# Will this change to a Trainium2 kernel pass its check?

The kernel runs 3 model parts in a row (tinystar, lstm, stablelm) on the 8 cores of one Trainium2 chip. It is written with Tile and Bass and kept as a source tree under src/, which a build step joins into one file. The check builds it, runs it in the instruction-level simulator with the race detector on, and compares the outputs with a reference. The source before the change passes.

## The change

~~~diff
--- a/src/stablelm/config.py
+++ b/src/stablelm/config.py
@@ -10,5 +10,5 @@
 PIECES = 16
 PER = SEQS // PIECES
 KEYS_BY = (("t1.att", 3), ("t1.up", 7), ("t1.down", 12), ("hand", 16))
-VALUES_BY = (("qkv", 4), ("scores", 12), ("values", 16))
+VALUES_BY = (("qkv", 12), ("scores", 14), ("values", 16))
 
~~~

## Review

The change moves two entries of VALUES_BY in config.py: qkv from 4 to 12 and scores from 12 to 14. This search asks where VALUES_BY, KEYS_BY, PIECES and PER are read in the source tree.

~~~text
$ grep -rnE 'VALUES_BY|KEYS_BY|PIECES|\bPER\b' src
src/tinystar/config.py:10:PIECES = 6
src/tinystar/config.py:11:DOWN_BLOCKS = HB // PIECES
src/tinystar/plan.py:38:        out += [Region(f"t.wup{l}.{i}", c.HIDDEN * 2, *up[l]) for i in range(c.PIECES)]
src/tinystar/plan.py:39:        out += [Region(f"t.wdown{l}.{i}", c.DOWN_BLOCKS * c.WIDTH * 2, *down[l]) for i in range(c.PIECES)]
src/tinystar/load.py:58:        for i in range(c.PIECES):
src/tinystar/load.py:64:        for i in range(c.PIECES):
src/stablelm/config.py:10:PIECES = 16
src/stablelm/config.py:11:PER = SEQS // PIECES
src/stablelm/config.py:12:KEYS_BY = (("t1.att", 3), ("t1.up", 7), ("t1.down", 12), ("hand", 16))
src/stablelm/config.py:13:VALUES_BY = (("qkv", 4), ("scores", 12), ("values", 16))
src/stablelm/layer.py:68:        while len(self.values) < dict(c.VALUES_BY)[stage]:
src/stablelm/plan.py:4:    piece = c.PER * 256 * 2
src/stablelm/plan.py:35:    out += [Region(f"s.k{i}", piece, since(c.KEYS_BY, i), "scores") for i in range(c.PIECES)]
src/stablelm/plan.py:36:    out += [Region(f"s.v{i}", piece, since(c.VALUES_BY, i), "values") for i in range(c.PIECES)]
src/stablelm/attend.py:14:                lhs = keys[b // c.PER][:, b % c.PER, blk * P : (blk + 1) * P]
src/stablelm/attend.py:76:                v = vs[b // c.PER][:, b % c.PER, blk * P : (blk + 1) * P]
src/stablelm/load.py:33:    tile = env.arena.tile(name, [P, c.PER, 256], BF16)
src/stablelm/load.py:34:    rows = past[i * c.PER : (i + 1) * c.PER].rearrange("b h s e -> b (h s e)").rearrange("b (p f) -> p b f", p=P)
src/stablelm/load.py:41:        while len(self.pieces) < dict(c.KEYS_BY)[stage]:
src/stablelm/load.py:48:        for i in range(c.PIECES):
src/stablelm/load.py:49:            for n in range(0, c.PER, 4):
~~~

VALUES_BY is read at layer.py line 68 and plan.py line 36, KEYS_BY at load.py line 41 and plan.py line 35. This read asks how plan.py turns the table into live spans, and which other regions it places beside s.v.

~~~text
$ cat -n src/stablelm/plan.py | sed -n '1,80p'
1	from src.common.arena import Region
2	from src.stablelm import config as c
3	def regions():
4	    piece = c.PER * 256 * 2
5	    out = [
6	        Region("s.wqkv", c.KB * 3 * c.SHARD * 2, "hand", "early"),
7	        Region("s.wo", c.KB * c.SHARD * 2, "values", "end"),
8	        Region("s.rows", 3 * c.SHARD * 2, "begin", "qkv"),
9	        Region("s.stack", 128 * 2, "begin", "begin"),
10	        Region("s.cols", 32 * 4, "begin", "qkv"),
11	        Region("s.turn", 2 * c.TURN * 4, "begin", "qkv"),
12	        Region("s.x", c.WIDTH * 2, "early", "end"),
13	        Region("s.hat", c.HALF * 2, "qkv", "qkv"),
14	        Region("s.h", c.KB * c.SEQS * 2, "qkv", "qkv"),
15	        Region("s.qk", 2 * c.SHARD * 4, "qkv", "qkv"),
16	        Region("s.prod", c.SHARD * 4, "qkv", "qkv"),
17	        Region("s.by0", 2 * 128 * 4, "qkv", "qkv"),
18	        Region("s.by1", 2 * 128 * 4, "qkv", "qkv"),
19	        Region("s.val", c.SHARD * 4, "qkv", "values"),
20	        Region("s.qdup", 2 * c.SHARD * 2, "qkv", "qkv"),
21	        Region("s.qz", c.SEQS * 8 * 2, "hand", "scores"),
22	        Region("s.pz", c.SEQS * 16 * 2, "scores", "values"),
23	        Region("s.sc", c.RES * c.SEQS * 4, "scores", "scores"),
24	        Region("s.e", c.RES * c.SEQS * 4, "scores", "values"),
25	        Region("s.p", c.RES * c.SEQS * 2, "scores", "values"),
26	        Region("s.new", c.SHARD * 4, "values", "values"),
27	        Region("s.half", c.HEADS * c.SEQS * 4, "values", "values"),
28	        Region("s.odd", c.HEADS * c.SEQS * 4, "values", "values"),
29	        Region("s.mix", 2 * c.SEQS * 2, "values", "values"),
30	        Region("s.all", 16 * c.SEQS * 2, "t1.up", "end"),
31	        Region("s.y", c.SHARD * 2, "values", "end"),
32	        Region("s.res", c.SHARD * 2, "qkv", "end"),
33	    ]
34	    since = lambda table, i: next(stage for stage, n in table if i < n)
35	    out += [Region(f"s.k{i}", piece, since(c.KEYS_BY, i), "scores") for i in range(c.PIECES)]
36	    out += [Region(f"s.v{i}", piece, since(c.VALUES_BY, i), "values") for i in range(c.PIECES)]
37	    return out
~~~

The search placed the loading loop for VALUES_BY at layer.py line 68. This read asks which queue and stage names that loop uses, and what stands around each stage.

~~~text
$ cat -n src/stablelm/layer.py | sed -n '1,80p'
1	from src.common.types import BF16, F32, P
2	from src.stablelm import config as c
3	from src.stablelm import attend, qkv
4	from src.stablelm.load import Keys, Weights, cache_piece
5	class StableLm:
6	    def __init__(self, env, ins):
7	        self.env, self.ins, self.w = env, ins, Weights(env, ins)
8	        self.ys = env.nc.dram_tensor("ys", [P, 8, c.SHARD], BF16)[:, :, :]
9	        self.keys, self.values = Keys(env, ins["stablelm_k_past"]), []
10	    def shared(self):
11	        self.all = self.env.arena.tile("s.all", [P, 8, 2, c.SEQS], BF16)
12	        return [self.all[:], self.ys]
13	    def begin(self):
14	        self.w.biases()
15	    def open(self):
16	        self.qz = self.env.arena.tile("s.qz", [P, c.HEADS, 2, c.SEQS], BF16)
17	        self.env.nc.gpsimd.memset(self.qz[:], 0.0)
18	    def chain(self, block, store_x, trail, out):
19	        env, nc, w = self.env, self.env.nc, self.w
20	        x = env.arena.tile("s.x", [P, c.WIDTH], BF16)
21	        for half in range(2):
22	            for k in range(0, 8, 4):
23	                block.trail(half, range(k, k + 4), trail)
24	                yield 1.1
25	            block.store(half, x)
26	        store_x(x)
27	        env.stream.issue(self.value_loads("qkv"))
28	        nc.gpsimd.tensor_copy(x[:, c.HALF :], x[:, 0 : c.HALF])
29	        res = env.arena.tile("s.res", [P, c.SHARD], BF16)
30	        nc.scalar.dma_start(out=res[:], in_=x[:, env.ds(env.pid * c.SHARD, c.SHARD)])
31	        hat = qkv.norm_rows(env, x)
32	        yield None
33	        h = qkv.norm_turned(env, w, hat)
34	        yield None
35	        qk, val = yield from qkv.project(env, w, h)
36	        qkv.rotate(env, w, qk)
37	        dup = qkv.double_queries(env, qk)
38	        snew = qkv.new_scores(env, qk)
39	        env.stream.issue(self.value_loads("scores"))
40	        yield None
41	        qkv.turn_queries(env, dup, self.qz)
42	        yield "keys"
43	        sc = yield from attend.scores(env, self.qz, self.keys.pieces)
44	        pz = env.arena.tile("s.pz", [P, 2, c.HEADS, 2, c.SEQS], BF16)
45	        nc.gpsimd.memset(pz[:], 0.0)
46	        env.stream.issue(self.value_loads("values"))
47	        env.stream.issue(w.out_loads())
48	        s = attend.turn_scores(env, sc)
49	        p, pnew = attend.softmax(env, s, snew)
50	        yield None
51	        attend.turn_weights(env, p, pz)
52	        half = attend.new_values(env, pnew, val)
53	        yield None
54	        accs = yield from attend.products(env, self.values, pz)
55	        mix = attend.combine(env, accs, half)
56	        env.exchange.gather(self.all[:].rearrange("p r k b -> p r (k b)"), mix[:].rearrange("p k b -> p (k b)"))
57	        yield None
58	        acc = env.arena.bank(5, [P, c.SHARD], F32, "y")
59	        for k in range(c.KB):
60	            nc.tensor.matmul(acc[:], lhsT=self.all[:, k // 2, k % 2, :], rhs=w.o[:, k, :], start=k == 0, stop=k == c.KB - 1)
61	        y = env.arena.tile("s.y", [P, c.SHARD], BF16)
62	        nc.vector.tensor_add(y[:], acc[:], res[:])
63	        yield 2.0
64	        nc.scalar.dma_start(out=self.ys[:, 0, :], in_=y[:])
65	        env.exchange.to_first(self.ys, y[:])
66	        env.exchange.store(out, self.ys.rearrange("b r n -> b (r n)"))
67	    def value_loads(self, stage):
68	        while len(self.values) < dict(c.VALUES_BY)[stage]:
69	            i = len(self.values)
70	            load = cache_piece(self.env, self.ins["stablelm_v_past"], f"s.v{i}", i)
71	            self.values.append(load[0])
72	            yield load
~~~

VALUES_BY feeds both the spans (plan.py line 36) and the loads (layer.py lines 27, 39 and 46). Pieces 4 to 11 now start at stage qkv and pieces 12 and 13 start at scores. The search gave PIECES and PER from config.py lines 10 and 11. This read asks for the widths needed to compute region sizes.

~~~text
$ cat -n src/stablelm/config.py | sed -n '1,20p'
1	from src.common.types import P
2	SEQS, WIDTH, HEADS, HEAD, PAST = 128, 2048, 4, 64, 128
3	SHARD = HEADS * HEAD
4	KB = WIDTH // P
5	HALF = 1024
6	EPS = 1e-06
7	SCALE = 0.125
8	TURN = 8
9	RES = 4
10	PIECES = 16
11	PER = SEQS // PIECES
12	KEYS_BY = (("t1.att", 3), ("t1.up", 7), ("t1.down", 12), ("hand", 16))
13	VALUES_BY = (("qkv", 4), ("scores", 12), ("values", 16))
~~~

Stage names such as t1.up, hand and qkv appear in plan.py of stablelm. This search asks where regions are made and consumed over the source tree.

~~~text
$ grep -rnE 'regions\(|STAGES|stages|"hand"|"early"|\.place\(|import .*plan' src
src/tinystar/plan.py:3:def regions():
src/tinystar/plan.py:26:        Region("t.out", c.WIDTH * 2, "hand", "early"),
src/schedule.py:10:from src.lstm import plan as lstm_plan
src/schedule.py:12:from src.stablelm import plan as stablelm_plan
src/schedule.py:14:from src.tinystar import plan as tinystar_plan
src/schedule.py:16:STAGES = ["begin", "t0.att", "t0.up", "t0.down", "t1.att", "t1.up", "t1.down", "hand", "early", "qkv", "scores", "values", "end"]
src/schedule.py:18:def regions():
src/schedule.py:19:    return consts.regions() + tinystar_plan.regions() + lstm_plan.regions() + stablelm_plan.regions()
src/schedule.py:22:        env = Env(tc, stack, Arena(tc, stack, regions(), STAGES))
src/schedule.py:84:        for loads in (stable.keys.loads("hand"), stable.w.qkv_loads(), lstm.slice_loads()):
src/common/arena.py:24:def layout(regions, stages, limit):
src/common/arena.py:25:    at = {s: n for n, s in enumerate(stages)}
src/common/arena.py:41:    def __init__(self, tc, stack, regions, stages):
src/common/arena.py:44:        self.where = layout(regions, stages, SBUF_BYTES)
src/common/consts.py:4:def regions():
src/lstm/plan.py:3:def regions():
src/lstm/plan.py:8:        Region("l.wo", c.KB * c.HIDDEN * 2, "t1.att", "early"),
src/lstm/plan.py:9:        Region("l.rows", c.HIDDEN * 2, "begin", "early"),
src/lstm/plan.py:13:        Region("l.h0", c.KB * c.SEQS * 2, "begin", "early"),
src/lstm/plan.py:16:        Region("l.xown", 2 * c.X_BLOCKS * c.CHUNK * 2, "hand", "hand"),
src/lstm/plan.py:17:        Region("l.x0", x, "t1.up", "early"),
src/lstm/plan.py:20:        Region("l.slice", 2 * c.SLOTS * c.CHUNK * 2, "early", "end"),
src/lstm/plan.py:22:        Region("l.wos", c.KB * 128 * 2, "early", "end"),
src/stablelm/config.py:12:KEYS_BY = (("t1.att", 3), ("t1.up", 7), ("t1.down", 12), ("hand", 16))
src/stablelm/plan.py:3:def regions():
src/stablelm/plan.py:6:        Region("s.wqkv", c.KB * 3 * c.SHARD * 2, "hand", "early"),
src/stablelm/plan.py:12:        Region("s.x", c.WIDTH * 2, "early", "end"),
src/stablelm/plan.py:21:        Region("s.qz", c.SEQS * 8 * 2, "hand", "scores"),
~~~

The search showed layout and Arena in arena.py, and s.wqkv ends at early in plan.py line 6 although layer.py line 35 passes the weights to project. This read asks how places are picked and whether overlapping regions get dependencies.

~~~text
$ cat -n src/common/arena.py | sed -n '1,70p'
1	import random
2	from dataclasses import dataclass
3	from src.common.types import BANK_BYTES
4	SBUF_BYTES = 186 * 1024
5	ALIGN = 64
6	TRIES = 20000
7	@dataclass(frozen=True)
8	class Region:
9	    name: str
10	    bytes: int
11	    first: str
12	    last: str
13	def first_fit(order):
14	    placed, where = [], {}
15	    for name, size, first, last in order:
16	        offset = 0
17	        for lo, hi in sorted((o, o + s) for o, s, b, e in placed if b <= last and first <= e):
18	            if offset + size <= lo:
19	                break
20	            offset = max(offset, hi)
21	        placed.append((offset, size, first, last))
22	        where[name] = offset
23	    return where, max(o + s for o, s, _, _ in placed)
24	def layout(regions, stages, limit):
25	    at = {s: n for n, s in enumerate(stages)}
26	    order = [(r.name, -(-r.bytes // ALIGN) * ALIGN, at[r.first], at[r.last]) for r in regions]
27	    assert len({r[0] for r in order}) == len(order), "arena: a region is listed twice"
28	    order.sort(key=lambda r: (-r[3], r[2], -r[1]))
29	    where, high = first_fit(order)
30	    rand = random.Random(0)
31	    for _ in range(TRIES):
32	        if high <= limit:
33	            return where
34	        other = order[:]
35	        other.insert(rand.randrange(len(other)), other.pop(rand.randrange(len(other))))
36	        there, top = first_fit(other)
37	        if top <= high:
38	            order, where, high = other, there, top
39	    raise ValueError(f"arena: the plan needs {high} bytes, {limit} are there")
40	class Arena:
41	    def __init__(self, tc, stack, regions, stages):
42	        self.tc, self.nc = tc, tc.nc
43	        self.regions = {r.name: r for r in regions}
44	        self.where = layout(regions, stages, SBUF_BYTES)
45	        self.sbuf = stack.enter_context(tc.sbuf_pool(name="arena", bufs=1))
46	        self.psum = stack.enter_context(tc.psum_pool(name="banks", bufs=1))
47	    def tile(self, name, shape, dtype):
48	        size = dtype_bytes(dtype)
49	        for n in shape[1:]:
50	            size *= n
51	        assert size <= self.regions[name].bytes, f"{name}: {size} bytes asked, {self.regions[name].bytes} planned"
52	        return self.sbuf.tile(list(shape), dtype, name=name.replace(".", "_"), tag=name, offset=self.where[name])
53	    def bank(self, first, shape, dtype, name="acc"):
54	        return self.psum.tile(list(shape), dtype, name=f"{name}_b{first}", tag=f"bank{first}", offset=first * BANK_BYTES)
55	def dtype_bytes(dtype):
56	    return {"bfloat16": 2, "float32": 4, "int32": 4, "uint32": 4}[str(dtype).split(".")[-1]]
~~~

The search showed in schedule.py that the stablelm, lstm and tinystar regions are joined with the constants. This read asks for the sizes and spans of the lstm regions.

~~~text
$ cat -n src/lstm/plan.py | sed -n '1,40p'
1	from src.common.arena import Region
2	from src.lstm import config as c
3	def regions():
4	    x = c.SLOTS * c.X_BLOCKS * c.CHUNK * 2
5	    return [
6	        Region("l.win", c.KB * 512 * 2, "t1.att", "values"),
7	        Region("l.wback", c.KB * 512 * 2, "t1.att", "values"),
8	        Region("l.wo", c.KB * c.HIDDEN * 2, "t1.att", "early"),
9	        Region("l.rows", c.HIDDEN * 2, "begin", "early"),
10	        Region("l.gates", 128 * 2, "begin", "values"),
11	        Region("l.pick", 4 * c.PAIR * 2, "begin", "values"),
12	        Region("l.h0raw", c.HIDDEN * 2, "begin", "begin"),
13	        Region("l.h0", c.KB * c.SEQS * 2, "begin", "early"),
14	        Region("l.c0raw", 128 * 2, "begin", "begin"),
15	        Region("l.cell", c.SEQS * 4, "begin", "end"),
16	        Region("l.xown", 2 * c.X_BLOCKS * c.CHUNK * 2, "hand", "hand"),
17	        Region("l.x0", x, "t1.up", "early"),
18	        Region("l.x1", x, "t1.up", "values"),
19	        Region("l.trail", c.KB * c.ROWS * 2, "t1.up", "end"),
20	        Region("l.slice", 2 * c.SLOTS * c.CHUNK * 2, "early", "end"),
21	        Region("l.part", 5 * 128 * 2, "values", "end"),
22	        Region("l.wos", c.KB * 128 * 2, "early", "end"),
23	        Region("l.bos", 128 * 2, "begin", "end"),
24	    ]
~~~

Layout uses first fit over spans sorted by last stage, first stage and size, so spans alone keep tiles apart. The hazards include a value load over s.wqkv, l.wo, l.rows, l.h0, l.x0 or t.out, which end at early, and the limit of 186 times 1024 bytes. This read asks when project reads the s.wqkv weights.

~~~text
$ cat -n src/stablelm/qkv.py | sed -n '1,80p'
1	from src.common.norm import gain_bias, normalize, row_stats, turn_rows
2	from src.common.types import ALU, AX, BF16, F32, P
3	from src.stablelm import config as c
4	BANKS = (4, 5)
5	def norm_rows(env, x):
6	    mean, rstd = row_stats(env, x, (slice(0, 512), slice(512, 1024)), c.EPS)
7	    hat = env.arena.tile("s.hat", [P, c.HALF], BF16)
8	    normalize(env, hat, x, mean, rstd, 512)
9	    return hat
10	def norm_turned(env, w, hat):
11	    h = env.arena.tile("s.h", [P, c.KB, P], BF16)
12	    for i, engine in enumerate(("dve", "act")):
13	        turned = env.arena.bank(BANKS[i], [P, 4, P], BF16, "turned")
14	        turn_rows(env.nc, turned, hat, env.consts.ident[:], range(4 * i, 4 * i + 4))
15	        for j in range(8):
16	            k = 4 * i + j % 4 + 8 * (j // 4)
17	            gain_bias(env.nc, engine, h[:, k, :], turned[:, j % 4, :], w.cols[:, k : k + 1], w.cols[:, 16 + k : 17 + k])
18	    return h
19	def project(env, w, h):
20	    nc, arena = env.nc, env.arena
21	    qk = arena.tile("s.qk", [P, 2, c.HEADS, c.HEAD], F32)
22	    val = arena.tile("s.val", [P, c.HEADS, c.HEAD], F32)
23	    for bank, part in zip(BANKS, (slice(0, 2), slice(2, 3))):
24	        n = part.stop - part.start
25	        acc = arena.bank(bank, [P, n, c.SHARD], F32, "qkv")
26	        nc.tensor.matmul(acc[:], lhsT=env.consts.ones[0:1, :], rhs=w.rows[:, part, :], start=True, stop=False)
27	        for k in range(c.KB):
28	            nc.tensor.matmul(acc[:], lhsT=h[:, k, :], rhs=w.qkv[:, k, part, :], start=False, stop=k == c.KB - 1)
29	            if k % 4 == 3:
30	                yield 0.55 * n
31	        flat = acc[:].rearrange("b i n -> b (i n)")
32	        if n == 2:
33	            nc.vector.tensor_copy(qk[:].rearrange("b i h e -> b (i h e)"), flat)
34	        else:
35	            nc.scalar.copy(val[:].rearrange("b h e -> b (h e)"), flat)
36	    return qk, val
37	def rotate(env, w, qk):
38	    nc = env.nc
39	    v = qk[:].rearrange("b i h e -> b (i h) e")
40	    pair = v[:, :, 0 : 2 * c.TURN].rearrange("b g (two n) -> b g two n", two=2)
41	    shape = [P, 8, 2, c.TURN]
42	    by = []
43	    for i in range(2):
44	        t = env.arena.tile(f"s.by{i}", shape, F32)
45	        angle = w.turn[:, i, :].unsqueeze(1).unsqueeze(1).broadcast_to(shape)
46	        nc.vector.tensor_tensor(t[:], pair, angle, op=ALU.mult)
47	        by.append(t)
48	    nc.vector.tensor_sub(pair[:, :, 0, :], by[0][:, :, 0, :], by[1][:, :, 1, :])
49	    nc.vector.tensor_add(pair[:, :, 1, :], by[0][:, :, 1, :], by[1][:, :, 0, :])
50	def new_scores(env, qk):
51	    nc = env.nc
52	    prod = env.arena.tile("s.prod", [P, c.HEADS, c.HEAD], F32)
53	    nc.gpsimd.tensor_tensor(prod[:], qk[:, 0], qk[:, 1], op=ALU.mult)
54	    out = env.small([P, c.HEADS], F32, "snew")
55	    nc.vector.tensor_reduce(out[:], prod[:], axis=AX.X, op=ALU.add)
56	    return out
57	def double_queries(env, qk):
58	    dup = env.arena.tile("s.qdup", [P, c.HEADS, 2, c.HEAD], BF16)
59	    env.nc.vector.tensor_copy(dup[:, :, 0, :], qk[:, 0])
60	    env.nc.scalar.copy(dup[:, :, 1, :], qk[:, 0])
61	    return dup
62	def turn_queries(env, dup, qz):
63	    nc = env.nc
64	    for i in range(2):
65	        turned = env.arena.bank(BANKS[i], [P, 2, P], BF16, "qt")
66	        for h in range(2):
67	            nc.tensor.transpose(turned[:, h, :], dup[:, 2 * i + h].rearrange("b two e -> b (two e)"), env.consts.ident[:])
68	        heads = slice(2 * i, 2 * i + 2)
69	        for r in range(2):
70	            rows = slice(64 * r, 64 * r + 64)
71	            if i:
72	                nc.scalar.copy(qz[rows, heads, r], turned[rows])
73	            else:
74	                nc.vector.tensor_copy(qz[rows, heads, r], turned[rows])
~~~

The lstm sizes are written with symbols such as KB, SLOTS and CHUNK. This read asks for their numbers.

~~~text
$ cat -n src/lstm/config.py | sed -n '1,40p'
1	from src.common.types import P
2	STEPS, SEQS, HIDDEN = 8, 96, 1024
3	ROWS = STEPS * SEQS
4	PAIR = 2 * SEQS
5	KB = HIDDEN // P
6	X_BLOCKS = 6
7	CHUNK, SLOTS = 64, 8
8	SKIP = 4
9	GATES = (0, 1, 3, 2)
10	ROW_BLOCKS = ROWS // P
11	def runs(first, count):
12	    out = []
13	    for n in range(count):
14	        half, slot = divmod(SKIP + first + n, SLOTS)
15	        if out and out[-1][0] == half:
16	            out[-1][2] += 1
17	        else:
18	            out.append([half, slot, 1, n])
19	    return out
~~~

The constants also join the arena in schedule.py line 19. This read asks for their sizes and spans.

~~~text
$ cat -n src/common/consts.py | sed -n '1,30p'
1	from src.common.arena import Region
2	from src.common.types import ALU, BANK_F32, BF16, F32, P
3	NEVER = -(2.0**100)
4	def regions():
5	    return [
6	        Region("const.ident", P * 2, "begin", "end"),
7	        Region("const.ident32", P * 4, "begin", "end"),
8	        Region("const.ones", P * 2, "begin", "end"),
9	        Region("const.power", 4, "begin", "end"),
10	        Region("const.wide", BANK_F32 * 2, "begin", "end"),
11	    ]
12	class Consts:
13	    def __init__(self, arena):
14	        nc = arena.nc
15	        self.ident32 = arena.tile("const.ident32", [P, P], F32)
16	        nc.gpsimd.memset(self.ident32[:], 1.0)
17	        diagonal(nc, self.ident32[:], ALU.is_equal, 0.0)
18	        self.ident = arena.tile("const.ident", [P, P], BF16)
19	        nc.vector.tensor_copy(self.ident[:], self.ident32[:])
20	        self.ones = arena.tile("const.ones", [P, P], BF16)
21	        nc.vector.memset(self.ones[:], 1.0)
22	        self.wide = arena.tile("const.wide", [P, BANK_F32], BF16)
23	        nc.vector.memset(self.wide[:], 1.0)
24	        self.power = arena.tile("const.power", [P, 1], F32)
25	        nc.vector.memset(self.power[:], -0.5)
26	def diagonal(nc, t, op, fill, sign=1):
27	    nc.gpsimd.affine_select(out=t, in_=t, pattern=[[-sign, t.shape[-1]]], compare_op=op, fill=fill, base=0, channel_multiplier=sign)
~~~

qkv.py line 28 reads w.qkv in project, after layer.py line 27 has issued the qkv value loads. This search asks which docs lines describe overlapping offsets, release of tiles, waits on released tiles and deadlock.

~~~text
$ grep -rnE 'overlap|offset=|[Dd]eadlock|release' docs
(library or docs, not printed)
~~~

In the docs, 02-tile.md line 48 covers tiles placed by offset. This read asks what happens when the overlaid tile is read after the new tile's first write.

~~~text
$ cat -n docs/trainium-docs/programming-models/02-tile.md | sed -n '40,100p'
(library or docs, not printed)
~~~

For tiles placed by offset, 02-tile.md says that a first write waits until older tiles that occupy the same bytes have been used for the last time, and that the compile stops with a deadlock where one instruction reads a tile and writes a second one that overlays it. The spans give 183936 bytes live at qkv, and s.wqkv adds 24576, past the limit of 190464. So s.wqkv must share bytes with tiles starting at qkv. Does the check report a cycle, a full plan or a pass?

## Verdict

1. The change starts s.v4 to s.v11 at qkv instead of scores, and s.v12 and s.v13 at scores instead of values. layer.py line 27 issues the eight earlier loads before project.
2. s.wqkv ends at early in plan.py line 6, but qkv.py line 28 reads it in stage qkv. The plan therefore lets tiles starting at qkv use its bytes.
3. Live bytes at qkv were 151168 and are now 183936 (eight pieces of 4096 more). With the 24576 of s.wqkv that is 208512, over 190464, so at least 18048 bytes are shared. Before, the sum was 175744, under the limit.
4. Tile makes a first write wait for the last use of the older tile (02-tile.md line 48). A value load on s.wqkv likely only waits for project. A tile that project needs cannot: s.h, and s.hat from which it is made, are written before it.
5. The initial first fit puts s.wqkv at 88256 to 112832 and s.h at 112320, so they share 512 bytes: s.h waits for matmuls that read s.h.
6. Still open: where the first fit is over the limit, the random search of arena.py lines 31 to 38 moves regions. It could part the two, or find no plan within 20000 tries (scores has 187328 bytes live).
7. The risk that weighs most is the cycle in step 5: likely a deadlock at build.

Forecast: deadlock.

## The check

~~~text
tile_stack_tinystar_lstm_stablelm.py: 30 modules, 1408 lines
E   concourse.bass_interp.DeadlockException: Deadlock detected!
E   Tile s_v3_2829 (needed by I-4894, InstRemoteWaitInc from src/common/stream.py:15) is waiting for a slot of tag 's.v3' of pool 'arena' (bufs=1); live tiles on the bytes of that tag's free slots: s_wqkv_2291.
E   Tile s_v6_2844 (needed by I-4909, InstRemoteWaitInc from src/common/stream.py:15) is waiting for a slot of tag 's.v6' of pool 'arena' (bufs=1); live tiles on the bytes of that tag's free slots: s_wqkv_2291.
E   Tile s_v7_2849 (needed by I-4914, InstRemoteWaitInc from src/common/stream.py:15) is waiting for a slot of tag 's.v7' of pool 'arena' (bufs=1); live tiles on the bytes of that tag's free slots: s_wqkv_2291.
E   Tile s_v14_3680 (needed by I-4949, InstRemoteWaitInc from src/common/stream.py:15) is waiting for a slot of tag 's.v14' of pool 'arena' (bufs=1); live tiles on the bytes of that tag's free slots: s_k3_1708.
E   Tile s_v15_3685 (needed by I-4954, InstRemoteWaitInc from src/common/stream.py:15) is waiting for a slot of tag 's.v15' of pool 'arena' (bufs=1); live tiles on the bytes of that tag's free slots: s_k4_1713, s_k5_1718.
E   Tile s_wo_3690 (needed by I-4959, InstRemoteWaitInc from src/common/stream.py:15) is waiting for a slot of tag 's.wo' of pool 'arena' (bufs=1); live tiles on the bytes of that tag's free slots: s_k2_1436, s_k6_1723.
E   Tile kt_b6_2910 (needed by I-2911, InstMatmult from src/stablelm/load.py:55) is waiting for a slot of tag 'bank6' of pool 'banks' (bufs=1); all of that tag's slots are held by kt_b6_2890.
E   Tile s_hat_2885 (needed by I-2886, InstTensorScalarPtr from src/common/norm.py:16) is waiting for a slot of tag 's.hat' of pool 'arena' (bufs=1); live tiles on the bytes of that tag's free slots: s_wqkv_2291.
E   If the tiles on a line above must be live at the same time, raise bufs= for their tag or give some of them another tag.
E   If tiles on the same bytes must be live at the same time, give one of them other bytes, for example with offset= or a larger ring window.
Core 0 deadlocked waiting for tile slot s_v3_2829 (space=SB, bytes=524288, tag=Some("s.v3_arena_95")) in I-4894
Core 0 deadlocked waiting for tile slot s_v6_2844 (space=SB, bytes=524288, tag=Some("s.v6_arena_95")) in I-4909
Core 0 deadlocked waiting for tile slot s_v7_2849 (space=SB, bytes=524288, tag=Some("s.v7_arena_95")) in I-4914
Core 0 deadlocked waiting for tile slot s_v14_3680 (space=SB, bytes=524288, tag=Some("s.v14_arena_95")) in I-4949
Core 0 deadlocked waiting for tile slot s_v15_3685 (space=SB, bytes=524288, tag=Some("s.v15_arena_95")) in I-4954
Core 0 deadlocked waiting for tile slot s_wo_3690 (space=SB, bytes=1048576, tag=Some("s.wo_arena_95")) in I-4959
Core 0 deadlocked waiting for tile slot kt_b6_2910 (space=PSUM, bytes=262144, tag=Some("bank6_banks_98")) in I-2911
Core 0 deadlocked waiting for tile slot s_hat_2885 (space=SB, bytes=262144, tag=Some("s.hat_arena_95")) in I-2886
(cores stuck: [0]; every core's waits and its program are in check.log)
1 failed
~~~

## Finding the cause

The check printed a deadlock: s.hat, s.v3, s.v6 and s.v7 wait for slots on the bytes of s.wqkv. The cycle reasoned for s.h happened with s.hat. Does a span for s.wqkv that reaches its real last use, with the largest count of qkv pieces that its bytes allow, pass the planner and the check?

The message names s.hat, written from norm.py line 16, waiting for a slot on bytes still held by s.wqkv. plan.py line 6 ends s.wqkv at early, but project reads it at qkv.py line 28, in stage qkv. The matmuls there need s.h, which is made from s.hat, so s.hat waits for matmuls that wait for s.hat. The change in config.py line 13 raised qkv from 4 to 12 pieces: 183936 live bytes plus 24576 of s.wqkv exceed 190464, so the planner had to reuse the bytes of s.wqkv. With s.wqkv live through qkv, seven pieces give 183936 - 20480 + 24576 = 188032 bytes, which is under the limit; eight give 192128, which is over it. Later pieces follow after project.

~~~diff
--- a/src/stablelm/config.py
+++ b/src/stablelm/config.py
@@ -10,5 +10,5 @@
 PIECES = 16
 PER = SEQS // PIECES
 KEYS_BY = (("t1.att", 3), ("t1.up", 7), ("t1.down", 12), ("hand", 16))
-VALUES_BY = (("qkv", 12), ("scores", 14), ("values", 16))
+VALUES_BY = (("qkv", 7), ("scores", 14), ("values", 16))
 
--- a/src/stablelm/plan.py
+++ b/src/stablelm/plan.py
@@ -3,7 +3,7 @@
 def regions():
     piece = c.PER * 256 * 2
     out = [
-        Region("s.wqkv", c.KB * 3 * c.SHARD * 2, "hand", "early"),
+        Region("s.wqkv", c.KB * 3 * c.SHARD * 2, "hand", "qkv"),
         Region("s.wo", c.KB * c.SHARD * 2, "values", "end"),
         Region("s.rows", 3 * c.SHARD * 2, "begin", "qkv"),
         Region("s.stack", 128 * 2, "begin", "begin"),
~~~

The planner likely finds a layout within 20000 tries, since 188032 bytes at qkv and 187328 at scores are below 190464. No tile that starts at qkv then lies on s.wqkv, the deadlock goes away, and the kernel passes. The remaining risk is that the search finds no layout and raises ValueError.

~~~text
tile_stack_tinystar_lstm_stablelm.py: 30 modules, 1408 lines
Relative error of output 0 in the simulator: 4.519e-03
Relative error of output 1 in the simulator: 4.793e-03
Relative error of output 2 in the simulator: 5.906e-03
1 passed
~~~

The fix was run again with one part left out at a time (lines of the changed kernel):
- src/stablelm/config.py:13: needed; without it: E   ValueError: arena: the plan needs 208512 bytes, 190464 are there
- src/stablelm/plan.py:6: not needed, the check passes without it.

What is left of the fix, which passes:

~~~diff
--- a/src/stablelm/config.py
+++ b/src/stablelm/config.py
@@ -10,5 +10,5 @@
 PIECES = 16
 PER = SEQS // PIECES
 KEYS_BY = (("t1.att", 3), ("t1.up", 7), ("t1.down", 12), ("hand", 16))
-VALUES_BY = (("qkv", 12), ("scores", 14), ("values", 16))
+VALUES_BY = (("qkv", 7), ("scores", 14), ("values", 16))
 
~~~

## Why

plan.py line 6 ends s.wqkv at early, yet project reads it at qkv.py line 28, after s.hat is written. With twelve value pieces from qkv, s.wqkv and the tiles live at qkv come to 208512 bytes, over the limit of 190464, so some had to share bytes. The build deadlocked: s.hat waited for bytes held by s.wqkv, whose readers need s.h, made from s.hat. s.v3, s.v6 and s.v7 waited on s.wqkv too; no run isolates their part. Seven pieces passed with line 6 unchanged; no output shows where that layout puts s.wqkv. In these runs, twelve pieces from qkv deadlocked with the short span, while four and seven, with sums of 175744 and 188032 bytes, passed with it.

Read before the verdict: src/stablelm/plan.py:1-80, src/stablelm/layer.py:1-80, src/stablelm/config.py:1-20, src/common/arena.py:1-70, src/lstm/plan.py:1-40, src/stablelm/qkv.py:1-80, src/lstm/config.py:1-40, src/common/consts.py:1-30, docs/trainium-docs/programming-models/02-tile.md:40-100.
